# Will this change to a Trainium2 kernel pass its check?

The kernel runs 3 model parts in a row (starcoder3, gmlpb, pe) on the 8 cores of one Trainium2 chip. It is written with Tile and Bass and kept as a source tree under src/, which a build step joins into one file. The check builds it, runs it in the instruction-level simulator with the race detector on, and compares the outputs with a reference. The source before the change passes.

## The change

~~~diff
--- a/src/gmlp/order.py
+++ b/src/gmlp/order.py
@@ -8,25 +8,22 @@
     for b in (0, 1):
         enter.norm_in(s, b, x, ready)
         fill(s, 11 - 2 * b)
-        if b == 0:
-            eplan.load(s, ("w_k", "w_q", "w_v", "w_o", "w_up"), [s.m["wu_over"]])
-        else:
+        if b:
             down.own(s, 0, range(4, 5), s.down_ring, s.act)
         enter.turn(s, b, ring)
         enter.seed(s, b, big)
         fill(s, 2)
         enter.project(s, b, big)
         if b == 0:
-            plan.load_win(s, 1, 1, (0, 1), [s.m["sv"], (s.pe, s.pe.n)])
+            win0_over = (s.pe, s.pe.n)
         else:
-            eplan.load(s, ("w_down",), [s.m["sv"]])
             down.send_rows(s, 0, [s.m["sv"]])
         fill(s, 20)
         gate.mix(s, b, big)
         if b == 0:
-            plan.load_win(s, 1, 1, (2, 3), [s.m["gate"]])
-            plan.load_win(s, 1, 0, range(4), ())
+            eplan.load(s, ("w_k", "w_q", "w_v"), [s.m["gate"], win0_over])
             eplan.load_bias(s)
+            plan.load_wout(s, 1, 1, [s.m["wu_over"]])
             down.settle(s)
             down.send(s, 0, 4, 1, after=s.m["gate"])
         gate.seed(s, b, big, x, ready)
@@ -43,7 +40,10 @@
             down.send(s, 1)
         x = out
     gate.send(s, ready)
-    s.sp.wait(s.m["all1", 0])
+    eplan.load(s, ("w_o",), [s.m["all1", 0]])
+    for j in (4, 5):
+        down.load(s, j)
+    eplan.load(s, ("w_up", "w_down"), ())
     eplan.load_scale(s, s.els, "ls_a", None)
     eplan.load_scale(s, s.elm, "ls_m", None)
     s.m["block1_over"] = [(s.pe, s.pe.n), (s.dve, s.dve.n), (s.act, s.act.n)]
--- a/src/gmlp/plan.py
+++ b/src/gmlp/plan.py
@@ -2,8 +2,8 @@
 from src.common.plan import region
 from src.gmlp.config import N
 def place(s):
-    s.win = [region(s, "E").take(f"win{b}", [128, 2, 4, 1536]) for b in (0, 1)]
-    places = [[("C", 6144), ("C", 12288)], [("E", 24576), ("F", 15360)]]
+    s.win = [region(s, x).take(f"win{b}", [128, 2, 4, 1536]) for b, x in enumerate("EF")]
+    places = [[("C", 6144), ("C", 12288)], [("E", 24576), ("A", 15360)]]
     s.wout = [[region(s, *x).take(f"wout{b}_{h}", [128, 6, 512]) for h, x in enumerate(p)] for b, p in enumerate(places)]
     d = region(s, "D")
     s.wpos_raw = d.take("wpos_raw", [128, 4, 512])
@@ -23,8 +23,8 @@
     assert d.at_ <= d.first + 24 * 1024
     s.bin_rows, s.bout_rows = [s.rows_a, s.rows_c], [s.rows_a[96:97, :512], s.rows_a[96:97, 512:]]
 def load_first(s, after):
-    load_win(s, 0, 1, range(4), ())
-    load_win(s, 0, 0, range(4), after)
+    load_win(s, 0, 1)
+    load_win(s, 0, 0, after)
     load_wout(s, 1, 0)
 def load_wout(s, b, h, after=()):
     mark = s.stream.load(s.wout[b][h], rows(s.ins[N + f"w_out{b}"])[:, 6 * h : 6 * h + 6], after)
@@ -41,11 +41,9 @@
     s.m["gsbs"] = []
     for b in (0, 1):
         s.m["gsbs"] += [st.load(s.gs[b], ins[N + f"g_s{b}"].partition_broadcast(128)), st.load(s.bs[b], ins[N + f"b_s{b}"].partition_broadcast(128))]
-def load_win(s, b, side, ks, after):
-    s.sp.wait(*after)
+def load_win(s, b, side, after=()):
     w = rows(s.ins[N + f"w_in{b}"])[:, :, 1536 * side : 1536 * side + 1536]
-    for k in ks:
-        s.m.setdefault(("win", b, side), []).append(s.stream.load(s.win[b][:, side, k : k + 1], w[:, k : k + 1]))
+    s.m["win", b, side] = s.stream.slices(s.win[b][:, side], w, 2, after)
 def load_wpos1(s):
     s.m["wpos", 1] = s.stream.load(s.wpos_raw, rows(s.ins[N + "w_pos1"]), s.m["pos_turned", 0])
 def load_bias1(s):
--- a/src/pe/plan.py
+++ b/src/pe/plan.py
@@ -4,15 +4,15 @@
 from src.common.plan import region
 from src.pe.config import N, T, D, TILES
 def place(s):
-    f, a, c, d = region(s, "E"), region(s, "A"), region(s, "C", 6144), region(s, "D")
-    s.ew = {n: a.take("e" + n, [128, k, m]) for n, k, m in (("w_k", 8, 128), ("w_q", 8, 128), ("w_v", 8, 128), ("w_o", 8, 128), ("w_up", 8, 512), ("w_down", 4, D))}
+    f, a, c, d, e = region(s, "F"), region(s, "A", 21504), region(s, "C", 6144), region(s, "D"), region(s, "E")
+    s.ew = {n: e.take("e" + n, [128, k, m]) for n, k, m in (("w_k", 8, 128), ("w_q", 8, 128), ("w_v", 8, 128), ("w_o", 8, 128), ("w_up", 8, 512), ("w_down", 4, D))}
     s.all1 = c.take("all1", [128, 4, 512])
     s.emixall = c.take("emixall", [128, 8, T])
     s.els = c.take("els", [128, 128])
-    under = lambda x, name, shape, dtype=F32: region(s, "E", x).take(name, shape, dtype)
+    under = lambda x, name, shape, dtype=F32: region(s, "F", x).take(name, shape, dtype)
     at = a.at_ - a.first
     s.etmp = Ring([region(s, "A", at + 3072 * i).take(f"etmp{i}", [128, 2, T], F32) for i in range(2)])
-    s.ehT, s.eh2 = a.take("ehT", [128, 8, T]), a.take("eh2", [128, 8, T])
+    s.ehT, s.eh2, s.elm = a.take("ehT", [128, 8, T]), a.take("eh2", [128, 8, T]), a.take("elm", [48, D])
     s.erows = under(f.at_ - f.first, "erows", [2, 2, T], BF)
     s.eq, s.ek, s.evT = (f.take(n, [128, T]) for n in ("eq", "ek", "evT"))
     s.ev = f.take("ev", [128, TILES, 128])
@@ -28,7 +28,6 @@
     assert f.at_ - f.first <= 24 * 1024
     s.ejunk = region(s, "F", 24 * 1024 + 1792).take("ejunk", [128, 128])
     s.epart, s.egot, s.y2 = d.take("epart", [128, TILES, D]), d.take("egot", [128, TILES, D]), d.take("y2", [48, D])
-    s.elm = region(s, "F", 21504).take("elm", [48, D])
     s.ebo = region(s, "F", 24 * 1024 + 1536).take("ebo", [1, 128])
     s.all2 = [s.nc.dram_tensor(f"all2_{h}", [T, 512], s.y2.dtype) for h in range(2)]
     s.out1 = s.nc.dram_tensor("out1", [2, 512, 256], s.y2.dtype)
--- a/src/star/down.py
+++ b/src/star/down.py
@@ -8,7 +8,8 @@
     b = region(s, "B")
     s.wd = [b.take(f"wd{j}", [128, 6, 512]) for j in range(6)]
     s.bd80 = region(s, "F", 15360).take("bd80", [80, D])
-    s.part = [region(s, "F", 5120 * (j % SLOTS)).take(f"part{j}", [128, TILES, 512]) for j in range(6)]
+    s.part = [region(s, "C").take("part0", [128, TILES, 512])]
+    s.part += [region(s, "A", 5120 * (j % SLOTS)).take(f"part{j}", [128, TILES, 512]) for j in range(1, 6)]
     s.got = [region(s, "G", s.xown_byte + 4096).take("got0", [128, TILES, 512])]
     s.got += [region(s, x, at).take(f"got{j}", [128, TILES, 512]) for j, x, at in ((1, "B", 0), (2, "B", 6144), (3, "D", 24576), (4, "B", 12288), (5, "D", 14336))]
     s.y0 = region(s, "C").take("y0", [80, D])
@@ -35,7 +36,7 @@
         last = pe.e.matmul(ps, lhsT=s.hid[:, k, t * 128 : (t + 1) * 128], rhs=s.wd[j][:, k], start=k == 0, stop=k == 5)
     done = pe.mark(last)
     def empty():
-        over = (s.m["attention_over"], s.m["part_sent", j - SLOTS] if j >= SLOTS else None)
+        over = (s.m["attention_over"], s.m["part_sent", j - SLOTS] if j > SLOTS else None)
         clock.wait(done, *over)
         out = s.part[j][:, t]
         mark = clock.mark(clock.e.copy(out, ps) if clock is s.act else clock.e.tensor_copy(out, ps))
@@ -59,7 +60,7 @@
     js, first, rows = slice(j * 512, (j + 1) * 512), 16 * tiles[0], 16 * (tiles[-1] + 1)
     res = s.x2s.rearrange("p R f -> p (R f)")[:rows, js]
     b, ps, mark = fold(s, s.got[j], tiles, rows, s.m["got", j], ring, res, s.m["x2b"])
-    clock.wait(mark)
+    clock.wait(mark, *s.m["part_sent", 0])
     out, src = s.y0[first:rows, js], ps[first:]
     done = clock.mark(clock.e.copy(out, src) if clock is s.act else clock.e.tensor_copy(out, src))
     ring.give(b, done)
--- a/src/star/order.py
+++ b/src/star/order.py
@@ -122,10 +122,11 @@
     s.m["attention_over"] = [(s.pe, s.pe.n), (s.dve, s.dve.n), (s.act, s.act.n), (s.pool, s.pool.n), *s.m["mix_read"]]
     ring = B(2, 3, 4)
     s.down_ring = B(5, 6, 7)
+    norm2.turn(s, 2, s.flip_ring)
     for m in range(6):
         _whole(s, up.block(s, 0, m, ring))
-        if m in (1, 3, 5):
-            norm2.turn(s, 2 + m // 2, s.flip_ring)
+        if m in (1, 4):
+            norm2.turn(s, 3 + m // 3, s.flip_ring)
         if m == 1:
             norm2.normalise(s, 4)
     down.send_residual(s)
@@ -143,11 +144,9 @@
     gplan.load_second(s, [(s.pe, s.pe.n)])
     eplan.load_early(s, [(s.act, s.act.n)])
     down.add_bias(s)
-    for j in (2, 3):
-        down.load(s, j)
-    gplan.load_wout(s, 1, 1, [s.m["x2b"]])
-    for j in (4, 5):
-        down.load(s, j)
+    for side in (1, 0):
+        gplan.load_win(s, 1, side, [s.m["x2b"]])
+    down.load(s, 2)
     for m in range(6):
         _whole(s, up.block(s, 2, m, ring))
         if m == 1:
@@ -166,6 +165,7 @@
     s.sp.wait(*up2_over, *s.m["got", 0])
     gplan.load_wpos1(s)
     gplan.load_bias1(s)
+    down.load(s, 3)
     down.own(s, 0, range(4), s.down_ring, s.act)
 def _whole(s, steps):
     for _ in steps:
~~~

## Review

The change moves win1, wout1_1, the e-weights, part0 to part5 and elm between regions E, F, A and C. Which lines of src/ place a tile with region(), and at which region letter and offset?

~~~text
$ grep -rnE 'region\(|\.at_|\.first' src
src/pe/plan.py:7:    f, a, c, d = region(s, "E"), region(s, "A"), region(s, "C", 6144), region(s, "D")
src/pe/plan.py:12:    under = lambda x, name, shape, dtype=F32: region(s, "E", x).take(name, shape, dtype)
src/pe/plan.py:13:    at = a.at_ - a.first
src/pe/plan.py:14:    s.etmp = Ring([region(s, "A", at + 3072 * i).take(f"etmp{i}", [128, 2, T], F32) for i in range(2)])
src/pe/plan.py:16:    s.erows = under(f.at_ - f.first, "erows", [2, 2, T], BF)
src/pe/plan.py:19:    s.espread = under(f.at_ - f.first, "espread", [128, 2, T])
src/pe/plan.py:23:    s.ewide = [None, under(f.at_ - f.first, "ewide1", [128, TILES, 128], BF)]
src/pe/plan.py:28:    assert f.at_ - f.first <= 24 * 1024
src/pe/plan.py:29:    s.ejunk = region(s, "F", 24 * 1024 + 1792).take("ejunk", [128, 128])
src/pe/plan.py:31:    s.elm = region(s, "F", 21504).take("elm", [48, D])
src/pe/plan.py:32:    s.ebo = region(s, "F", 24 * 1024 + 1536).take("ebo", [1, 128])
src/pe/plan.py:35:    g = region(s, "G", 2304, 4864)
src/pe/plan.py:38:    q = region(s, "G", s.xown_byte, s.xown_byte + 4096)
src/pe/plan.py:39:    r = region(s, "G", s.xown_byte + 8192, s.q_byte)
src/schedule.py:29:    g = s.g = region(s, "G")
src/schedule.py:37:    early = s.early = region(s, "B", 28 * 1024)
src/schedule.py:43:    s.q_byte = g.at_ - g.first
src/common/arena.py:23:        self.arena, self.first, self.last, self.at_ = arena, first, last, first
src/common/arena.py:28:        t = self.arena.at(name, self.at_, shape, dtype)
src/common/arena.py:29:        self.at_ += (n + 31) // 32 * 32
src/common/arena.py:30:        assert self.at_ <= self.last, (name, self.at_, self.last)
src/common/arena.py:33:        self.at_ = self.first
src/common/plan.py:12:def region(s, span, first=0, last=None):
src/gmlp/plan.py:5:    s.win = [region(s, "E").take(f"win{b}", [128, 2, 4, 1536]) for b in (0, 1)]
src/gmlp/plan.py:7:    s.wout = [[region(s, *x).take(f"wout{b}_{h}", [128, 6, 512]) for h, x in enumerate(p)] for b, p in enumerate(places)]
src/gmlp/plan.py:8:    d = region(s, "D")
src/gmlp/plan.py:13:    old = region(s, "G", s.xown_byte)
src/gmlp/plan.py:21:    d.at_ = max(d.at_, d.first + 20 * 1024)
src/gmlp/plan.py:23:    assert d.at_ <= d.first + 24 * 1024
src/star/down.py:8:    b = region(s, "B")
src/star/down.py:10:    s.bd80 = region(s, "F", 15360).take("bd80", [80, D])
src/star/down.py:11:    s.part = [region(s, "F", 5120 * (j % SLOTS)).take(f"part{j}", [128, TILES, 512]) for j in range(6)]
src/star/down.py:12:    s.got = [region(s, "G", s.xown_byte + 4096).take("got0", [128, TILES, 512])]
src/star/down.py:13:    s.got += [region(s, x, at).take(f"got{j}", [128, TILES, 512]) for j, x, at in ((1, "B", 0), (2, "B", 6144), (3, "D", 24576), (4, "B", 12288), (5, "D", 14336))]
src/star/down.py:14:    s.y0 = region(s, "C").take("y0", [80, D])
src/star/first.py:7:    f, b, d = region(s, "F"), region(s, "B"), region(s, "D")
src/star/first.py:12:    s.ln_junk = region(s, "D", 18432).take("ln_junk", [128, D])
src/star/norm2.py:9:    t = region(s, "G", 2304, 2304 + 2560)
src/star/norm2.py:15:    s.h2 = region(s, "D").take("h2", [128, TILES, 8, 3, 128])
src/star/up.py:6:    s.wu = region(s, "A").take("wu", [128, 24, 768])
(49 lines in all)
~~~

The grep listed placements of src/ in regions A to G through region() in src/common/plan.py. What are the byte spans of the regions there, and what else does that file define?

~~~text
$ cat -n src/common/plan.py | sed -n '1,80p'
1	from src.common.arena import Region
2	from src.common.kit import KB
3	SPANS = {
4	    "G": (0, 30),
5	    "A": (30, 66),
6	    "B": (66, 102),
7	    "C": (102, 120),
8	    "D": (120, 150),
9	    "E": (150, 180),
10	    "F": (180, 206),
11	}
12	def region(s, span, first=0, last=None):
13	    a, b = SPANS[span]
14	    return Region(s.arena, a * KB + first, a * KB + last if last else b * KB)
~~~

In src/star/order.py the diff moves the loads of win1 and wout1_1. What runs in order around those lines?

~~~text
$ cat -n src/star/order.py | sed -n '105,184p'
105	        if 2 <= u < 17:
106	            attend.turn(s, u - 2, s.flip_ring)
107	        yield
108	def back(s):
109	    B = s.banks.ring
110	    wo = B(0, 1)
111	    for _ in range(5):
112	        next(s.attention)
113	    for t in range(5):
114	        for third, _ in enumerate(out.tile(s, t, wo)):
115	            next(s.attention, None)
116	            if t in (2, 3) and third == 0:
117	                norm2.turn(s, t - 2, s.flip_ring)
118	        norm2.send_stats(s, t)
119	        if t:
120	            norm2.normalise(s, t - 1)
121	    s.preload(ACT.Gelu_apprx_tanh)
122	    s.m["attention_over"] = [(s.pe, s.pe.n), (s.dve, s.dve.n), (s.act, s.act.n), (s.pool, s.pool.n), *s.m["mix_read"]]
123	    ring = B(2, 3, 4)
124	    s.down_ring = B(5, 6, 7)
125	    for m in range(6):
126	        _whole(s, up.block(s, 0, m, ring))
127	        if m in (1, 3, 5):
128	            norm2.turn(s, 2 + m // 2, s.flip_ring)
129	        if m == 1:
130	            norm2.normalise(s, 4)
131	    down.send_residual(s)
132	    for m in range(6):
133	        _whole(s, up.block(s, 1, m, ring))
134	        if m == 0:
135	            up0_over = [(s.pe, s.pe.n)]
136	    s.sp.wait(s.m["h2", 4], *s.m["attention_over"], *(s.m["acc", 1, j] for j in range(3)), s.m["vT", 1], s.m["kv_read", 1])
137	    down.load(s, 0)
138	    down.load_bias(s, ())
139	    gplan.load_wpos0(s, up0_over)
140	    down.load(s, 1)
141	    for h in (0, 1):
142	        gplan.load_wout(s, 0, h)
143	    gplan.load_second(s, [(s.pe, s.pe.n)])
144	    eplan.load_early(s, [(s.act, s.act.n)])
145	    down.add_bias(s)
146	    for j in (2, 3):
147	        down.load(s, j)
148	    gplan.load_wout(s, 1, 1, [s.m["x2b"]])
149	    for j in (4, 5):
150	        down.load(s, j)
151	    for m in range(6):
152	        _whole(s, up.block(s, 2, m, ring))
153	        if m == 1:
154	            for t in range(3):
155	                _whole(s, down.partial(s, 0, t, s.down_ring, (s.dve, s.act)[t % 2]))
156	            down.send(s, 0, 0, 3)
157	    up2_over = [(s.pe, s.pe.n)]
158	    s.bulk = _bulk(s)
159	    fill(s, 24)
160	    down.settle(s)
161	    _whole(s, down.partial(s, 0, 3, s.down_ring, s.dve))
162	    down.send(s, 0, 3, 1)
163	    fill(s, 4)
164	    pos.turn(s, 0, B(1, 2))
165	    fill(s, 5)
166	    s.sp.wait(*up2_over, *s.m["got", 0])
167	    gplan.load_wpos1(s)
168	    gplan.load_bias1(s)
169	    down.own(s, 0, range(4), s.down_ring, s.act)
170	def _whole(s, steps):
171	    for _ in steps:
172	        pass
173	    down.settle(s)
174	def _bulk(s):
175	    for m in range(6):
176	        down.settle(s)
177	        yield from up.block(s, 3, m, s.down_ring)
178	    s.m["wu_over"] = (s.pe, s.pe.n)
179	    for j, t in [(0, 4)] + [(j, t) for j in range(1, 6) for t in range(5)]:
180	        down.settle(s)
181	        yield from down.partial(s, j, t, s.down_ring, s.act)
182	def fill(s, n):
183	    down.settle(s)
184	    for _ in range(n):
~~~

Region A spans kilobytes 30 to 66, B 66 to 102, C 102 to 120, D 120 to 150, E 150 to 180 and F 180 to 206; _bulk() yields up.block(3) and then partials up to j = 5. When are wd, part and got written, read and waited for in src/star/down.py?

~~~text
$ cat -n src/star/down.py | sed -n '1,80p'
1	from src.common.fold import fold
2	from src.common.kit import ALU, rows
3	from src.common.plan import region
4	from src.star.config import N, CHUNKS, TILES, D
5	SLOTS = 3
6	ROWS = ((0, 1), (1, 2), (3, 2), (5, 1))
7	def place(s):
8	    b = region(s, "B")
9	    s.wd = [b.take(f"wd{j}", [128, 6, 512]) for j in range(6)]
10	    s.bd80 = region(s, "F", 15360).take("bd80", [80, D])
11	    s.part = [region(s, "F", 5120 * (j % SLOTS)).take(f"part{j}", [128, TILES, 512]) for j in range(6)]
12	    s.got = [region(s, "G", s.xown_byte + 4096).take("got0", [128, TILES, 512])]
13	    s.got += [region(s, x, at).take(f"got{j}", [128, TILES, 512]) for j, x, at in ((1, "B", 0), (2, "B", 6144), (3, "D", 24576), (4, "B", 12288), (5, "D", 14336))]
14	    s.y0 = region(s, "C").take("y0", [80, D])
15	    s.all0 = [s.nc.dram_tensor(f"all0_{r}", [2 * n, 640, 256], s.y0.dtype) for r, (_, n) in enumerate(ROWS)]
16	def load(s, j, after=()):
17	    s.m["wd", j] = s.stream.load(s.wd[j], rows(s.ins[N + "w_down"])[:, :, 512 * j : 512 * j + 512], after)
18	def load_bias(s, after):
19	    s.m["bd80"] = s.stream.load(s.bd80, s.ins[N + "b_down"].partition_broadcast(80), after)
20	def send_residual(s):
21	    s.m["x2s"] = s.exchange.scatter("x2", s.x2s, s.x2, "R (S p) i f -> S (i p) R f", [s.m["x2", t] for t in range(TILES)])
22	    s.m["residual_sent"] = s.exchange.read
23	def add_bias(s):
24	    x = s.x2s.rearrange("p R f -> p (R f)")
25	    s.dve.wait(s.m["x2s"], s.m["bd80"])
26	    s.m["x2b"] = s.dve.mark(s.dve.e.tensor_tensor(x, x, s.bd80, ALU.add))
27	def partial(s, j, t, ring, clock):
28	    pe = s.pe
29	    c = next(i for i, (f, n) in enumerate(CHUNKS) if f <= t < f + n)
30	    b, ps = ring.take(pe)
31	    pe.wait(s.m["hid", c], s.m["wd", j])
32	    for k in range(6):
33	        if k:
34	            yield
35	        last = pe.e.matmul(ps, lhsT=s.hid[:, k, t * 128 : (t + 1) * 128], rhs=s.wd[j][:, k], start=k == 0, stop=k == 5)
36	    done = pe.mark(last)
37	    def empty():
38	        over = (s.m["attention_over"], s.m["part_sent", j - SLOTS] if j >= SLOTS else None)
39	        clock.wait(done, *over)
40	        out = s.part[j][:, t]
41	        mark = clock.mark(clock.e.copy(out, ps) if clock is s.act else clock.e.tensor_copy(out, ps))
42	        ring.give(b, mark)
43	        s.m["partial", j, t] = mark
44	    s.unsettled = empty
45	    yield
46	def settle(s):
47	    empty, s.unsettled = s.unsettled, None
48	    if empty:
49	        empty()
50	def send(s, j, t0=0, n=TILES, after=None):
51	    marks = [s.m["partial", j, t] for t in range(t0, t0 + n)]
52	    if (j, t0) == (0, 0):
53	        marks.append(s.exchange.signal("free", [s.m["residual_sent"], *s.m["h_read"]]))
54	    tiles = slice(t0, t0 + n)
55	    mark = s.exchange.scatter(f"dn{j}_{t0}", s.got[j][:, tiles], s.part[j][:, tiles], "R (S p) i f -> S (R p) i f", [*marks, after])
56	    s.m.setdefault(("got", j), []).append(mark)
57	    s.m.setdefault(("part_sent", j), []).append(s.exchange.read)
58	def own(s, j, tiles, ring, clock):
59	    js, first, rows = slice(j * 512, (j + 1) * 512), 16 * tiles[0], 16 * (tiles[-1] + 1)
60	    res = s.x2s.rearrange("p R f -> p (R f)")[:rows, js]
61	    b, ps, mark = fold(s, s.got[j], tiles, rows, s.m["got", j], ring, res, s.m["x2b"])
62	    clock.wait(mark)
63	    out, src = s.y0[first:rows, js], ps[first:]
64	    done = clock.mark(clock.e.copy(out, src) if clock is s.act else clock.e.tensor_copy(out, src))
65	    ring.give(b, done)
66	    s.m["folded", j, tiles[0]] = mark
67	    s.m["y0", j] = [*s.m.get(("y0", j), []), done]
68	def send_rows(s, r, after=()):
69	    f, w = ROWS[r]
70	    out = s.all0[r][:, :, :].rearrange("c (i s p) f -> s i p c f", s=8, p=16)
71	    ready = [*(m for j in range(f, f + w) for m in s.m["y0", j]), *after]
72	    s.m["all0", r] = s.exchange.to_root(f"y0_{r}", lambda rank: [(out[rank], s.y0[:, f * 512 : (f + w) * 512])], ready)
~~~

partial() waits for the hid mark of its tile's chunk and the wd mark of j before its matmuls read wd, and own() adds a wait for the part_sent marks of part0, which now lies at C 0 with y0. Whether a partial comes up early depends on the users of s.bulk. Which lines of src/ call fill or use s.stream?

~~~text
$ grep -rnE 'fill\(|bulk|stream|part_sent|slices|wu_over|load_win|load_wout|attention_over|"win"' src
src/pe/order.py:13:    fill(s, 26)
src/pe/order.py:33:            fill(s, 3 if u else 5)
src/pe/order.py:44:            fill(s, 4)
src/pe/order.py:51:    fill(s, 12)
src/pe/order.py:56:    fill(s, 3)
src/pe/order.py:59:    fill(s, 99)
src/pe/plan.py:47:    st, ins = s.stream, s.ins
src/pe/plan.py:51:    s.m["ebd"] = s.stream.load(s.rows_c[96:97, :], s.ins[N + "b_down"].unsqueeze(0))
src/pe/plan.py:55:        s.m["e", n] = s.stream.load(s.ew[n], rows(s.ins[N + n]))
src/pe/plan.py:57:    s.m["e" + name] = s.stream.load(out, s.ins[N + name].partition_broadcast(out.shape[0]), [after])
src/pe/plan.py:61:        s.m["out1"] = s.stream.load(s.out1[c].rearrange("(i p) f -> p i f", p=128), s.all1[:, :, 256 * c : 256 * c + 256], ready)
src/common/stream.py:15:    def slices(self, out, in_, step, after=()):
src/common/state.py:5:from src.common.stream import Stream
src/common/state.py:16:        self.stream = Stream(tc, self.sp)
src/common/consts.py:3:def fill(s, t, value, *cuts):
src/common/consts.py:15:    s.m["ident"] = fill(s, t["ident"], 0.0, (eq, 1.0, 0, [[-1, 128]], 1))
src/common/consts.py:16:    s.m["ones"] = fill(s, t["ones"], 1.0)
src/common/consts.py:17:    s.m["rot_half"] = fill(s, t["rot_half"], 0.0, (eq, -1.0, -64, [[-1, 128]], 1), (eq, 1.0, 64, [[-1, 128]], 1))
src/common/consts.py:18:    s.m["diag"] = fill(s, t["diag"], 0.0, (ge, HIDDEN, 0, [[-1, 128]], 1))
src/common/consts.py:19:    s.m["edge"] = fill(s, t["edge"], 0.0, (gt, HIDDEN, 0, [[1, 128]], -1))
src/gmlp/order.py:10:        fill(s, 11 - 2 * b)
src/gmlp/order.py:12:            eplan.load(s, ("w_k", "w_q", "w_v", "w_o", "w_up"), [s.m["wu_over"]])
src/gmlp/order.py:17:        fill(s, 2)
src/gmlp/order.py:20:            plan.load_win(s, 1, 1, (0, 1), [s.m["sv"], (s.pe, s.pe.n)])
src/gmlp/order.py:24:        fill(s, 20)
src/gmlp/order.py:27:            plan.load_win(s, 1, 1, (2, 3), [s.m["gate"]])
src/gmlp/order.py:28:            plan.load_win(s, 1, 0, range(4), ())
src/gmlp/order.py:34:            fill(s, 4)
src/gmlp/order.py:36:            fill(s, 5)
src/gmlp/order.py:38:            fill(s, 13)
src/gmlp/plan.py:26:    load_win(s, 0, 1, range(4), ())
src/gmlp/plan.py:27:    load_win(s, 0, 0, range(4), after)
src/gmlp/plan.py:28:    load_wout(s, 1, 0)
src/gmlp/plan.py:29:def load_wout(s, b, h, after=()):
src/gmlp/plan.py:30:    mark = s.stream.load(s.wout[b][h], rows(s.ins[N + f"w_out{b}"])[:, 6 * h : 6 * h + 6], after)
src/gmlp/plan.py:33:    return [s.stream.load(out[32 * i : 32 * i + 1, :], b[i * 1024 : (i + 1) * 1024].unsqueeze(0)) for i in range(3)]
src/gmlp/plan.py:35:    s.m["wpos", 0] = s.stream.load(s.wpos_raw, rows(s.ins[N + "w_pos0"]), after)
src/gmlp/plan.py:37:    st, ins = s.stream, s.ins
src/gmlp/plan.py:44:def load_win(s, b, side, ks, after):
src/gmlp/plan.py:48:        s.m.setdefault(("win", b, side), []).append(s.stream.load(s.win[b][:, side, k : k + 1], w[:, k : k + 1]))
(64 lines in all)
~~~

In src/pe/plan.py etmp is placed at a.at_ - a.first, which now begins at zero of A, under part3 and part4. What else does that file place in E, F, A and C?

~~~text
$ cat -n src/pe/plan.py | sed -n '1,75p'
1	from src.common import softmax
2	from src.common.clock import Ring
3	from src.common.kit import BF, F32, rows
4	from src.common.plan import region
5	from src.pe.config import N, T, D, TILES
6	def place(s):
7	    f, a, c, d = region(s, "E"), region(s, "A"), region(s, "C", 6144), region(s, "D")
8	    s.ew = {n: a.take("e" + n, [128, k, m]) for n, k, m in (("w_k", 8, 128), ("w_q", 8, 128), ("w_v", 8, 128), ("w_o", 8, 128), ("w_up", 8, 512), ("w_down", 4, D))}
9	    s.all1 = c.take("all1", [128, 4, 512])
10	    s.emixall = c.take("emixall", [128, 8, T])
11	    s.els = c.take("els", [128, 128])
12	    under = lambda x, name, shape, dtype=F32: region(s, "E", x).take(name, shape, dtype)
13	    at = a.at_ - a.first
14	    s.etmp = Ring([region(s, "A", at + 3072 * i).take(f"etmp{i}", [128, 2, T], F32) for i in range(2)])
15	    s.ehT, s.eh2 = a.take("ehT", [128, 8, T]), a.take("eh2", [128, 8, T])
16	    s.erows = under(f.at_ - f.first, "erows", [2, 2, T], BF)
17	    s.eq, s.ek, s.evT = (f.take(n, [128, T]) for n in ("eq", "ek", "evT"))
18	    s.ev = f.take("ev", [128, TILES, 128])
19	    s.espread = under(f.at_ - f.first, "espread", [128, 2, T])
20	    s.exn = Ring([f.take(f"exn{i}", [128, 512]) for i in range(3)])
21	    s.epT = Ring([f.take(f"epT{i}", [128, TILES, T]) for i in range(2)])
22	    s.e_soft = softmax.rings(f, "esm", T)
23	    s.ewide = [None, under(f.at_ - f.first, "ewide1", [128, TILES, 128], BF)]
24	    s.ehown, s.emix = f.take("ehown", [128, T]), f.take("emix", [128, T])
25	    s.ex2, s.exown = f.take("ex2", [128, TILES, 128]), f.take("exown", [128, TILES, 128])
26	    s.ehid, s.ex2s = f.take("ehid", [128, 4, T]), f.take("ex2s", [48, 8, 128])
27	    s.ehn = Ring([f.take(f"ehn{i}", [128, 128]) for i in range(2)])
28	    assert f.at_ - f.first <= 24 * 1024
29	    s.ejunk = region(s, "F", 24 * 1024 + 1792).take("ejunk", [128, 128])
30	    s.epart, s.egot, s.y2 = d.take("epart", [128, TILES, D]), d.take("egot", [128, TILES, D]), d.take("y2", [48, D])
31	    s.elm = region(s, "F", 21504).take("elm", [48, D])
32	    s.ebo = region(s, "F", 24 * 1024 + 1536).take("ebo", [1, 128])
33	    s.all2 = [s.nc.dram_tensor(f"all2_{h}", [T, 512], s.y2.dtype) for h in range(2)]
34	    s.out1 = s.nc.dram_tensor("out1", [2, 512, 256], s.y2.dtype)
35	    g = region(s, "G", 2304, 4864)
36	    s.ecos, s.esin = g.take("ecos", [128, T]), g.take("esin", [128, T])
37	    s.eraw = [g.take(f"eraw{i}", [128, TILES, 32]) for i in range(2)]
38	    q = region(s, "G", s.xown_byte, s.xown_byte + 4096)
39	    r = region(s, "G", s.xown_byte + 8192, s.q_byte)
40	    s.ewide[0] = r.take("ewide0", [128, TILES, 128])
41	    s.e_rope = [Ring([x.take(f"erope_{n}{i}", [128, T]) for i in range(2)]) for n, x in zip("sab", (q, q, r))]
42	    s.est, s.egot_st, s.etot = q.take("est", [128, TILES, 2], F32), q.take("egot_st", [128, 8, TILES, 2], F32), q.take("etot", [128, TILES, 2], F32)
43	    s.egb, s.egw, s.evals = q.take("egb", [128, 8, 2]), q.take("egw", [128, 4, 2], F32), q.take("evals", [128, TILES, 2], F32)
44	    s.ehilo = q.take("ehilo", [128, TILES, 2, 2])
45	    s.esmall, s.eln = q.take("esmall", [128, 3, TILES], F32), q.take("eln", [128, TILES, 8], F32)
46	def load_early(s, after):
47	    st, ins = s.stream, s.ins
48	    s.m["etab"] = [st.load(r, ins[N + n].rearrange("(p t) w -> p t w", p=128), after) for n, r in zip(("cos", "sin"), s.eraw)]
49	    s.m["ebo"] = st.load(s.ebo, ins[N + "b_o"].unsqueeze(0))
50	def load_bias(s):
51	    s.m["ebd"] = s.stream.load(s.rows_c[96:97, :], s.ins[N + "b_down"].unsqueeze(0))
52	def load(s, names, after):
53	    s.sp.wait(*after)
54	    for n in names:
55	        s.m["e", n] = s.stream.load(s.ew[n], rows(s.ins[N + n]))
56	def load_scale(s, out, name, after):
57	    s.m["e" + name] = s.stream.load(out, s.ins[N + name].partition_broadcast(out.shape[0]), [after])
58	def store_y1(s):
59	    ready = [s.m["all1", 0], s.m["all1", 3]]
60	    for c in range(2):
61	        s.m["out1"] = s.stream.load(s.out1[c].rearrange("(i p) f -> p i f", p=128), s.all1[:, :, 256 * c : 256 * c + 256], ready)
~~~

The list of 40 lines showed fill calls in src/pe/order.py lines 13 to 59. Which steps of that file come while the last partials of star still run?

~~~text
$ cat -n src/pe/order.py | sed -n '1,80p'
1	from src.common import consts
2	from src.common.kit import ACT
3	from src.pe import attend, enter, mlp, out, plan, qkv
4	from src.star import down
5	from src.star.order import fill
6	def run(s):
7	    B = s.banks.ring
8	    own = lambda j, ring: down.own(s, j, range(5), ring, s.act)
9	    consts.build_late(s)
10	    s.preload(ACT.Exp)
11	    qkv.tables(s, B(1, 2))
12	    own(1, s.down_ring)
13	    fill(s, 26)
14	    enter.own_columns(s, s.pid["pool"])
15	    plan.store_y1(s)
16	    down.settle(s)
17	    down.send(s, 2, after=s.m["all1", 0])
18	    down.send(s, 3)
19	    enter.normalise(s, [B(i) for i in (1, 2, 3, 4)])
20	    own(2, s.down_ring)
21	    down.send_rows(s, 1)
22	    big, small = B(1, 2), B(3, 4)
23	    sr, tr, mr = B(0, 2), B(3, 4), B(1)
24	    k, q = qkv.block(s, "w_k", big), qkv.block(s, "w_q", big)
25	    qkv.evacuate(s, "w_k", k, big, small)
26	    v = qkv.block(s, "w_v", big)
27	    qkv.evacuate(s, "w_q", q, big, small)
28	    qkv.evacuate(s, "w_v", v, big, small)
29	    for u in range(9):
30	        if u < 6:
31	            attend.scores(s, u, sr)
32	            attend.start(s, u, sr)
33	            fill(s, 3 if u else 5)
34	        if 1 <= u < 7:
35	            attend.finish(s, u - 1)
36	        if u == 1:
37	            qkv.turn_v(s, small)
38	        if u == 6:
39	            down.settle(s)
40	            down.send(s, 4)
41	        if u in (5, 8):
42	            attend.product(s, (u - 5) // 3, mr)
43	        if u == 7:
44	            fill(s, 4)
45	        if 2 <= u < 8:
46	            attend.turn(s, u - 2, tr)
47	    attend.send(s)
48	    s.preload(ACT.Gelu_apprx_tanh)
49	    own_ring, out_ring = B(0, 1), B(2, 3)
50	    own(3, own_ring)
51	    fill(s, 12)
52	    out.weight_sums(s, B(4))
53	    for t in range(3):
54	        out.tile(s, t, out_ring)
55	    out.send_stats(s)
56	    fill(s, 3)
57	    out.send_x2(s, B(4))
58	    own(4, own_ring)
59	    fill(s, 99)
60	    down.settle(s)
61	    down.send(s, 5)
62	    out.statistics(s, [B(3), B(4)])
63	    down.send_rows(s, 2, [s.m["eh2"]])
64	    mlp.up(s, B(1, 2, 3, 4))
65	    out.send_residual(s)
66	    own(5, own_ring)
67	    down.send_rows(s, 3)
68	    mlp.down(s, B(4, 5, 6, 7))
69	    mlp.own(s, B(1, 2))
~~~

etmp0 and etmp1 now lie at A 0 and A 3072, part3 at A 0 and part4 at A 5120, and order.py lines 17 to 40 send parts 2, 3 and 4. Which lines in src/ take etmp?

~~~text
$ grep -rnE 'etmp|arena|block1_over|elm\b|"eelm|els_|ls_m' src
src/pe/mlp.py:15:        i, tmp = s.etmp.take(dve)
src/pe/mlp.py:23:        s.etmp.give(i, mark)
src/pe/mlp.py:35:            clock.wait(done, *s.m["block1_over"])
src/pe/mlp.py:45:    dve.wait(mark, s.m["els_m"], s.m["ex2s"])
src/pe/mlp.py:48:        m = dve.mark(dve.e.tensor_tensor(s.y2[:, js], ps[64 * j : 64 * j + 48, :], s.elm[:, js], ALU.mult))
src/pe/plan.py:14:    s.etmp = Ring([region(s, "A", at + 3072 * i).take(f"etmp{i}", [128, 2, T], F32) for i in range(2)])
src/pe/plan.py:31:    s.elm = region(s, "F", 21504).take("elm", [48, D])
src/pe/enter.py:8:    s.pool.wait(s.m["all1", 0], s.m["block1_over"])
src/pe/enter.py:12:    dve.wait(s.m["all1", 0], s.m["block1_over"])
src/pe/enter.py:28:    act.wait(s.m["block1_over"])
src/pe/out.py:16:    dve.wait(done, s.m["els_a"], s.m["exown"])
src/schedule.py:16:        s.banks = Banks(s.arena)
src/schedule.py:58:    rest = [t[:] for t in s.arena.placed]
src/schedule.py:61:    done[s.act.sem, s.act.n] = rest + [b[:] for b in s.arena.banks]
src/common/arena.py:22:    def __init__(self, arena, first, last):
src/common/arena.py:23:        self.arena, self.first, self.last, self.at_ = arena, first, last, first
src/common/arena.py:28:        t = self.arena.at(name, self.at_, shape, dtype)
src/common/banks.py:3:    def __init__(self, arena):
src/common/banks.py:4:        self.ap = [b[:, :] for b in arena.banks]
src/common/state.py:2:from src.common.arena import Arena
src/common/state.py:10:        self.arena = Arena(nc, stack)
src/common/plan.py:1:from src.common.arena import Region
src/common/plan.py:14:    return Region(s.arena, a * KB + first, a * KB + last if last else b * KB)
src/build.py:3:The modules import each other as usual, by full path: "from src.common.arena import place", "from src.common import arena".
src/gmlp/order.py:48:    eplan.load_scale(s, s.elm, "ls_m", None)
src/gmlp/order.py:49:    s.m["block1_over"] = [(s.pe, s.pe.n), (s.dve, s.dve.n), (s.act, s.act.n)]
~~~

etmp is taken at src/pe/mlp.py line 15. Where does mlp.py wait before it writes etmp, and do its waits cover the DMA reads of part3 and part4 by the exchange?

~~~text
$ cat -n src/pe/mlp.py | sed -n '1,60p'
1	from src.common.fold import fold_halves
2	from src.common.kit import ALU, ACT
3	from src.pe.config import T, TILES
4	def up(s, ring):
5	    pe, act, dve, blocks = s.pe, s.act, s.dve, []
6	    for m in range(4):
7	        b, ps = ring.take(pe)
8	        pe.wait(s.m["e", "w_up"], s.m["eh2"])
9	        for k in range(8):
10	            last = pe.e.matmul(ps[:, :T], lhsT=s.ew["w_up"][:, k, m * 128 : (m + 1) * 128], rhs=s.eh2[:, k], start=k == 0, stop=k == 7)
11	        blocks.append((b, ps[:, :T], pe.mark(last)))
12	    rstd, shift = s.espread[:, 0], s.espread[:, 1]
13	    dve.wait(*s.m["spread"], s.m["egw"])
14	    for m, (b, ps, done) in enumerate(blocks):
15	        i, tmp = s.etmp.take(dve)
16	        dve.wait(done)
17	        x = dve.mark(dve.e.tensor_tensor(tmp[:, 0], ps, rstd, ALU.mult))
18	        ring.give(b, x)
19	        dve.wait(x)
20	        x = dve.mark(dve.e.scalar_tensor_tensor(tmp[:, 1], shift, s.egw[:, m, 0:1], tmp[:, 0], ALU.mult, ALU.add))
21	        act.wait(x)
22	        mark = act.mark(act.e.activation(s.ehid[:, m], tmp[:, 1], ACT.Gelu_apprx_tanh, bias=s.egw[:, m, 1:2], scale=1.0))
23	        s.etmp.give(i, mark)
24	    s.m["ehid"] = mark
25	def down(s, ring):
26	    pe, marks = s.pe, []
27	    for j in range(2):
28	        for t in range(TILES):
29	            b, ps = ring.take(pe)
30	            pe.wait(s.m["e", "w_down"], s.m["ehid"])
31	            for k in range(4):
32	                last = pe.e.matmul(ps, lhsT=s.ehid[:, k, t * 128 : (t + 1) * 128], rhs=s.ew["w_down"][:, k, j * 512 : (j + 1) * 512], start=k == 0, stop=k == 3)
33	            done = pe.mark(last)
34	            clock = s.dve if t % 2 else s.act
35	            clock.wait(done, *s.m["block1_over"])
36	            out = s.epart[:, t, j * 512 : (j + 1) * 512]
37	            mark = clock.mark(clock.e.copy(out, ps) if clock is s.act else clock.e.tensor_copy(out, ps))
38	            ring.give(b, mark)
39	            marks.append(mark)
40	        s.m["egot", j] = s.exchange.scatter(f"edn{j}", s.egot[:, :, j * 512 : (j + 1) * 512], s.epart[:, :, j * 512 : (j + 1) * 512], "R (S p) i f -> S (R p) i f", marks)
41	def own(s, ring):
42	    dve = s.dve
43	    bias = (s.c["ones"][96:97, :48], s.rows_c[96:97, :], s.m["ebd"])
44	    b, ps, mark = fold_halves(s, s.egot, range(TILES), 512, [s.m["egot", 0], s.m["egot", 1]], ring, bias)
45	    dve.wait(mark, s.m["els_m"], s.m["ex2s"])
46	    for j in range(2):
47	        js = slice(512 * j, 512 * j + 512)
48	        m = dve.mark(dve.e.tensor_tensor(s.y2[:, js], ps[64 * j : 64 * j + 48, :], s.elm[:, js], ALU.mult))
49	        dve.wait(m)
50	        mark = dve.mark(dve.e.tensor_tensor(s.y2[:, js], s.y2[:, js], s.ex2s.rearrange("p R f -> p (R f)")[:, js], ALU.add))
51	        out = s.all2[j][:, :].rearrange("(i s p) f -> s i p f", s=8, p=16)
52	        s.m["all2", j] = s.exchange.to_root(f"y2_{j}", lambda rank: [(out[rank], s.y2[:, js])], [mark])
53	    ring.give(b, m)
~~~

mlp.up writes etmp on dve after waits on spread, egw and the w_up matmuls, and no line of it names part_sent. Which file holds exchange.scatter and its read mark?

~~~text
$ grep -rnE 'self\.read|def (scatter|to_root|signal|gather|send|free)|class Exchange|\.read\b' src
src/pe/attend.py:35:def send(s):
src/pe/out.py:24:def send_stats(s):
src/pe/out.py:26:def send_residual(s):
src/pe/out.py:28:def send_x2(s, ring):
src/common/exchange.py:5:class Exchange:
src/common/exchange.py:20:        self.last[i] = self.read = lane.expect(self.pool.e.remote_dma_broadcast_local_sem_inc)
src/common/exchange.py:22:    def signal(self, name, after=()):
src/common/exchange.py:29:    def gather(self, name, out, in_, pattern, after=(), **sizes):
src/common/exchange.py:31:    def scatter(self, name, out, in_, pattern, after=(), **sizes):
src/common/exchange.py:33:    def to_root(self, name, parts_of, after=()):
src/common/exchange.py:62:        self.last[i] = self.read = lane.expect(most)
src/gmlp/gate.py:31:    s.m["mixed_free"] = [s.exchange.read]
src/gmlp/gate.py:68:def send(s, ready):
src/gmlp/enter.py:58:def send_side(s, b):
src/gmlp/enter.py:66:    s.m["v_sent"] = s.exchange.read
src/star/down.py:20:def send_residual(s):
src/star/down.py:22:    s.m["residual_sent"] = s.exchange.read
src/star/down.py:50:def send(s, j, t0=0, n=TILES, after=None):
src/star/down.py:57:    s.m.setdefault(("part_sent", j), []).append(s.exchange.read)
src/star/down.py:68:def send_rows(s, r, after=()):
src/star/norm2.py:16:def send_stats(s, t):
src/star/norm2.py:38:    s.m["h_read"] = [*s.m.get("h_read", []), s.exchange.read]
src/star/attend.py:60:def send(s, t):
src/star/attend.py:62:    s.m["mix_read"].append(s.exchange.read)
src/star/qkv.py:61:def send_kv(s, p, i, ps, ring):
src/star/qkv.py:70:    s.m["kv_read", p] = s.exchange.read
~~~

The exchange is in src/common/exchange.py with a read mark at lines 20 and 62 and a last mark per lane. How many lanes does it have, and does a later exchange wait for the read mark of an earlier one, so that part3 and part4 are known to be read?

~~~text
$ cat -n src/common/exchange.py | sed -n '1,75p'
1	from concourse.replica_groups import CoreAddress, get_dma_mask_from_physical, logical_to_physical_core_id
2	from src.common.clock import Count
3	LANES = 6
4	ROOT_TOTAL = 96
5	class Exchange:
6	    def __init__(self, tc, pool):
7	        self.tc, self.pool, self.n = tc, pool, 0
8	        self.lanes = [Count(tc, f"sent{i}") for i in range(LANES)]
9	        self.last = [None] * LANES
10	    def _lane(self):
11	        i = self.n % LANES
12	        self.n += 1
13	        self.pool.wait(self.last[i])
14	        return i, self.lanes[i]
15	    def _send(self, name, out, in_, after, sizes, **form):
16	        arrived = Count(self.tc, "x_" + name)
17	        i, lane = self._lane()
18	        self.pool.wait(*after)
19	        self.pool.e.remote_dma_broadcast_einops(out, in_, arrived.sem, lane.sem, sizes=sizes or None, **form)
20	        self.last[i] = self.read = lane.expect(self.pool.e.remote_dma_broadcast_local_sem_inc)
21	        return arrived.expect(16)
22	    def signal(self, name, after=()):
23	        arrived = Count(self.tc, "x_" + name)
24	        i, lane = self._lane()
25	        self.pool.wait(*after)
26	        ins = self.pool.e.remote_sem_update_broadcast(arrived.sem, lane.sem).ins
27	        self.last[i] = lane.expect(ins.local_sem_inc())
28	        return arrived.expect(ins.remote_sem_inc())
29	    def gather(self, name, out, in_, pattern, after=(), **sizes):
30	        return self._send(name, out, in_, after, sizes, repeat=pattern)
31	    def scatter(self, name, out, in_, pattern, after=(), **sizes):
32	        return self._send(name, out, in_, after, sizes, rearrange=pattern)
33	    def to_root(self, name, parts_of, after=()):
34	        n = len(parts_of(0))
35	        return self._direct(name, lambda rank: [(0, out, in_) for out, in_ in parts_of(rank)], 16 * n, ROOT_TOTAL * n, after, True)
36	    def to_group(self, name, parts_of, after=()):
37	        near = lambda rank: [(4 * (rank // 4) + r, out, in_) for out, in_ in parts_of(rank) for r in range(4)]
38	        n = 16 * len(near(0))
39	        return self._direct(name, near, n, n, after, False)
40	    def _direct(self, name, sends_of, most, total, after, to_root):
41	        arrived = Count(self.tc, "x_" + name)
42	        i, lane = self._lane()
43	        local, arrivals = {}, [0] * 8
44	        for arm in self.pool.e.switch_core_id():
45	            for count, n in after:
46	                self.pool.e.wait_ge(count.sem, n)
47	            rank, base = arm.logical % 8, arm.logical - arm.logical % 8
48	            engines = 0
49	            for to, out, in_ in sends_of(rank):
50	                phys = logical_to_physical_core_id(base + to, arm.node_id_4)
51	                peer, mask = CoreAddress.from_physical(phys), get_dma_mask_from_physical(arm.pa.phys, phys)
52	                self.pool.e.remote_dma(out, in_, arrived.sem, lane.sem, peer.pnc, peer.rid, mask)
53	                engines += mask.bit_count()
54	                if rank not in local:
55	                    arrivals[to] += mask.bit_count()
56	            local[rank] = engines
57	            if engines < most:
58	                self.pool.e.nop().then_inc(lane.sem, most - engines)
59	            if to_root and rank:
60	                self.pool.e.nop().then_inc(arrived.sem, total)
61	        assert all(a == total or not a for a in arrivals), arrivals
62	        self.last[i] = self.read = lane.expect(most)
63	        return arrived.expect(total)
~~~

There are 6 lanes, and the pool engine waits for the exchange 6 places earlier before it starts one, and that wait covers part4 if it reaches dve before etmp. send_stats and send_x2 precede own(4) in order.py, so their arrivals do not show that other cores took part4. Which exchanges lie in src/pe between send(4) and mlp.up?

~~~text
$ grep -rnE 'exchange\.|m\["spread"\]|part_sent|def (send|own_columns|normalise|product|finish|turn)\b' src/pe
src/pe/mlp.py:13:    dve.wait(*s.m["spread"], s.m["egw"])
src/pe/mlp.py:40:        s.m["egot", j] = s.exchange.scatter(f"edn{j}", s.egot[:, :, j * 512 : (j + 1) * 512], s.epart[:, :, j * 512 : (j + 1) * 512], "R (S p) i f -> S (R p) i f", marks)
src/pe/mlp.py:52:        s.m["all2", j] = s.exchange.to_root(f"y2_{j}", lambda rank: [(out[rank], s.y2[:, js])], [mark])
src/pe/enter.py:6:def own_columns(s, pid):
src/pe/enter.py:10:def normalise(s, rings):
src/pe/attend.py:13:def finish(s, u):
src/pe/attend.py:15:def turn(s, u, ring):
src/pe/attend.py:23:def product(s, h, ring):
src/pe/attend.py:35:def send(s):
src/pe/attend.py:36:    s.m["emixall"] = s.exchange.gather("emix", s.emixall, s.emix, "R p t -> S p R t", [s.m["emix", h] for h in (0, 1)])
src/pe/out.py:25:    s.m["est"] = s.exchange.gather("est", s.egot_st, s.est, "R p i t -> S p R i t", [s.m["ex2", t] for t in range(TILES)])
src/pe/out.py:27:    s.m["ex2s"] = s.exchange.scatter("ex2", s.ex2s, s.ex2, "R (S p) i f -> S (i p) R f", [s.m["ex2", t] for t in range(TILES)])
src/pe/out.py:39:    s.m["eh2"] = s.exchange.gather("eh", s.eh2, s.ehown, "R p t -> S p R t", [mark])
src/pe/out.py:61:    s.m["spread"] = norm.spread(s, vals, s.ehilo, s.erows, s.espread, rings)
~~~

Exchanges after send(4) are emix, est and eh before own(4), then send(5) and send_rows(2): five after it, so the lane wait of six places comes only with ex2 after mlp.up. By the lines read, etmp in A lies over part3 and part4 with no wait by dve for the part_sent marks of those two before it writes. Does the run report that pair?

## Verdict

1. The change moves part1 to part5 to A at 5120 * (j % 3), part0 to C 0, win1 to F, the pe weights to E. In pe/plan.py, the region a now starts at A 21504 and nothing is taken before line 13, so at is 0: etmp0 lies at A 0 and etmp1 at A 3072. Before, etmp lay at A 24576, under ehT, and part in F.
2. part3 is A 0 to 5120, part4 A 5120 to 10240; etmp1 ends at 6144. send(3) and send(4) read them by DMA.
3. mlp.py lines 13 to 20 wait for spread, egw and the matmuls (eh2), not part_sent.
4. Lanes (exchange.py, LANES 6): after send(4) come emix, est, eh, send(5), send_rows(2), then mlp.up; a wait for send(4) comes with ex2, later. send(3) is waited for by pool at send(5), after eh.
5. own(4) follows send_x2, so eh2 does not show that peers received part4. Ring order through emix and est might count as proof; this is open.
6. Closed: part0 against y0 by part_sent 0; win1 against bd80 by x2b; E weights by gate and win0_over; parts 1 to 5 against wu by PE order.
7. Step 4 weighs most: likely a data race.

Forecast: data race.

## The check

~~~text
tile_stack_starcoder3_gmlpb_pe.py: 39 modules, 1849 lines
E   concourse.bass_interp.WorkerRaceCondition: Worker process crashed during simulation: 1 (exit code 1), 2 (exit code 1), 3 (exit code 1), 4 (exit code 1), 5 (exit code 1), 6 (exit code 1), 7 (exit code 1), 8 (exit code 1)
E   Worker 1 raised bass_rust.RaceCondition: Single-core race (core 0)
E   WRITE(timed_kernel/etmp1_249) without proper synchronization with prior op READ(timed_kernel/part4_205) that updates sent4 to 96, but this WRITE only waited on sent4 >= 80. The prior op reads the source of core 0's remote-DMA group 56: 8 of 8 directions arrived; core 0 semaphore 158: arrival value 2, this WRITE is ordered after 16; core 5 semaphore 158: arrival value 16, this WRITE is ordered after 0; core 6 semaphore 158: arrival value 16, this WRITE is ordered after 0; core 1 semaphore 158: arrival value 16, this WRITE is ordered after 0; core 2 semaphore 158: arrival value 16, this WRITE is ordered after 0; core 4 semaphore 158: arrival value 16, this WRITE is ordered after 0; core 7 semaphore 158: arrival value 16, this WRITE is ordered after 0; core 3 semaphore 158: arrival value 16, this WRITE is ordered after 0 (semaphore values counted in increments since the start of the program).
E   Prior Instruction I-24031 :  PL RemoteDMABroadcastHostgenTriggerAnt wait:S[act]>=184 out=[dt.bfloat16@timed_kernel/got4_211_set:[[2560, 128], [1, 2560]]] in=[dt.bfloat16@timed_kernel/part4_205_set:[[2560, 128], [1, 2560]]] contiguous_bytes=5120 remote_sem=158 remote_sem_name=x_dn4_0 local_sem_update=SyncUpdate(sync_type='semaphore', id=120, ant_name='sent4', update_mode='sem-add-imm', update_value=16, update_reg=None) src_stride_d=4194304 src_stride_i=262144 src_stride_j=0 dst_stride_s=4194304 dst_stride_i=262144 dst_stride_j=0 dim_i=16 dim_j=1 dst_shared=False cce=0 cce_dtype=0 replica_group_size=8 port_peer_only=False  layer=timed_kernel
E   Current Instruction I-27592 : DVE TensorScalarPtr wait:S[dve]>=347 out=[dt.float32@timed_kernel/etmp1_249_set+384:[[768, 128], [1, 384]]] in=[dt.float32@timed_kernel/espread_258_set+384:[[768, 128], [1, 384]], dt.float32@timed_kernel/egw_303_set+2:[[8, 128], [1, 1]], dt.float32@timed_kernel/etmp1_249_set:[[768, 128], [1, 384]]] op0=AluOpType.mult reverse0=False op1=AluOpType.add reverse1=False apply_transpose=False is_tensor_scalar_addr=False is_scalar_tensor_tensor=True is_tensor_tensor_scan=False negate_second_output=False  update:S[dve]++1 layer=timed_kernel
E   Prior READ AP: PhysicalAccessPattern(ap=[[2560, 16], [1, 2560]], offset=0, dtype=dt.bfloat16, dynamic_ap_info=None, memref='timed_kernel/part4_205', memsetref='timed_kernel/part4_205_set', shape_register=None, bass_ap=None)
E   Current WRITE AP: PhysicalAccessPattern(ap=[[768, 128], [1, 384]], offset=384, dtype=dt.float32, dynamic_ap_info=None, memref='timed_kernel/etmp1_249', memsetref='timed_kernel/etmp1_249_set', shape_register=None, bass_ap=None)
E   Shadow view of prior READ:1610
E   Shadow view of current WRITE:2313
E   Prior Instruction Traceback:
E     File "test_sim_stack_starcoder3_gmlpb_pe.py", line 1161, in test_tile_stack_starcoder3_gmlpb_pe
E       _rtest()
E     File "test_sim_stack_starcoder3_gmlpb_pe.py", line 867, in test_tile_stack_starcoder3_gmlpb_pe
E       _ret = tile_stack_starcoder3_gmlpb_pe_kernel(tc, ins, outs)
E     File "src/main.py:16, in tile_stack_starcoder3_gmlpb_pe_kernel
E       schedule__run(tc, {k: whole(v) for k, v in ins.items()}, [whole(o) for o in outs])
E     File "src/schedule.py:24, in schedule__run
E       pe_order__run(s)
E     File "src/pe/order.py:40, in pe_order__run
E       star_down__send(s, 4)
E     File "src/star/down.py:56, in star_down__send
E       mark = s.exchange.scatter(f"dn{j}_{t0}", s.got[j][:, tiles], s.part[j][:, tiles], "R (S p) i f -> S (R p) i f", [*marks, after])
E     File "src/common/exchange.py:32, in scatter
E       return self._send(name, out, in_, after, sizes, rearrange=pattern)
E     File "src/common/exchange.py:19, in _send
E       self.pool.e.remote_dma_broadcast_einops(out, in_, arrived.sem, lane.sem, sizes=sizes or None, **form)
E     File "concourse/bass.py", line 830, in remote_dma_broadcast_einops
E   Current Instruction Traceback:
E     File "test_sim_stack_starcoder3_gmlpb_pe.py", line 1161, in test_tile_stack_starcoder3_gmlpb_pe
E       _rtest()
E     File "test_sim_stack_starcoder3_gmlpb_pe.py", line 867, in test_tile_stack_starcoder3_gmlpb_pe
E       _ret = tile_stack_starcoder3_gmlpb_pe_kernel(tc, ins, outs)
E     File "src/main.py:16, in tile_stack_starcoder3_gmlpb_pe_kernel
E       schedule__run(tc, {k: whole(v) for k, v in ins.items()}, [whole(o) for o in outs])
E     File "src/schedule.py:24, in schedule__run
E       pe_order__run(s)
E     File "src/pe/order.py:64, in pe_order__run
E       pe_mlp__up(s, B(1, 2, 3, 4))
E     File "src/pe/mlp.py:20, in pe_mlp__up
E       x = dve.mark(dve.e.scalar_tensor_tensor(tmp[:, 1], shift, s.egw[:, m, 0:1], tmp[:, 0], common_kit__ALU.mult, common_kit__ALU.add))
E   caused by RuntimeError: in instruction I-27592: OpDebugInfo(OpDebugInfoData { op_name: None, tensorizer_id: None, filename: Some("tile_stack_starcoder3_gmlpb_pe.py"), lineno: Some(1555), bass_funcname: Some("pe_mlp__up"), kernel_name: Some("test_tile_stack_starcoder3_gmlpb_pe:timed_kernel"), 
E   (The other workers' errors are in this exception's `raised`, and on stderr.)
1 failed
~~~

## Finding the cause

The run reports etmp1 written by DVE at mlp.py line 20 without order after send(4)'s read of part4: the write waited for sent4 at 80, and the read raises it to 96. Before the change etmp began where ehT begins. Which lines of src/ write and read ehT?

~~~text
$ grep -rnE 'ehT\b' src
src/pe/plan.py:15:    s.ehT, s.eh2, s.elm = a.take("ehT", [128, 8, T]), a.take("eh2", [128, 8, T]), a.take("elm", [48, D])
src/pe/enter.py:29:    s.m["ehT"] = [None] * 8
src/pe/enter.py:34:            out, src, g, b = s.ehT[:, kk], half(banks[k][1])[:, :384], col(s, N + "g_a", kk), col(s, N + "b_a", kk)
src/pe/enter.py:36:            s.m["ehT"][kk] = e.mark(ins)
src/pe/enter.py:37:        rings[k].give(banks[k][0], s.m["ehT"][k + 4])
src/pe/qkv.py:13:        pe.wait(s.m["ehT"][k])
src/pe/qkv.py:14:        last = pe.e.matmul(ps[:, :T], lhsT=s.ew[name][:, k], rhs=s.ehT[:, k], start=k == 0, stop=k == 7)
~~~

The grep named the users of ehT. Which engines write ehT in src/pe/enter.py, and which waits precede the writes?

~~~text
$ cat -n src/pe/enter.py | sed -n '1,50p'
1	from src.common import norm
2	from src.common.banks import half
3	from src.common.kit import ALU, ACT
4	from src.common.vectors import col
5	from src.pe.config import N, TILES
6	def own_columns(s, pid):
7	    from_ = s.all1[:, 0:TILES, s.ds((pid % 4) * 128, 128)]
8	    s.pool.wait(s.m["all1", 0], s.m["block1_over"])
9	    s.m["exown"] = s.pool.mark(s.pool.e.tensor_copy(s.exown, from_))
10	def normalise(s, rings):
11	    dve, pe, act = s.dve, s.pe, s.act
12	    dve.wait(s.m["all1", 0], s.m["block1_over"])
13	    for t in range(TILES):
14	        last = dve.e.bn_stats(s.eln[:, t, 0:6], s.all1[:, t])
15	    dve.wait(dve.mark(last))
16	    for t in range(TILES):
17	        last = dve.e.bn_aggr(s.eln[:, t, 6:8], s.eln[:, t, 0:6])
18	    norm.rsqrt(s, s.eln[:, :, 7], s.esmall[:, 0], s.esmall[:, 1], [dve.mark(last)])
19	    banks = [r.take(pe) for r in rings]
20	    for t in range(TILES):
21	        slot, xn = s.exn.take(dve)
22	        mark = dve.mark(dve.e.tensor_scalar(xn, s.all1[:, t], s.eln[:, t, 6:7], s.esmall[:, 0, t : t + 1], ALU.subtract, ALU.mult))
23	        pe.wait(mark)
24	        for k in range(4):
25	            last = pe.e.transpose(half(banks[k][1])[:, t * 128 : (t + 1) * 128], xn[:, k * 128 : (k + 1) * 128], s.c["ident"])
26	        done = pe.mark(last)
27	        s.exn.give(slot, done)
28	    act.wait(s.m["block1_over"])
29	    s.m["ehT"] = [None] * 8
30	    for k in range(4):
31	        e = dve if k % 2 else act
32	        e.wait(done)
33	        for kk in (k, k + 4):
34	            out, src, g, b = s.ehT[:, kk], half(banks[k][1])[:, :384], col(s, N + "g_a", kk), col(s, N + "b_a", kk)
35	            ins = act.e.activation(out, src, ACT.Identity, bias=b, scale=g) if e is act else dve.e.tensor_scalar(out, src, g, b, ALU.mult, ALU.add)
36	            s.m["ehT"][kk] = e.mark(ins)
37	        rings[k].give(banks[k][0], s.m["ehT"][k + 4])
~~~

enter.py showed how ehT is filled. Which engine reads it in src/pe/qkv.py, and is each read ahead of the w_up matmuls that dve waits for before etmp?

~~~text
$ cat -n src/pe/qkv.py | sed -n '1,50p'
1	from src.common import rope
2	from src.common.banks import half
3	from src.common.kit import ALU
4	from src.common.vectors import col
5	from src.pe.config import N, SCALE, T, TILES
6	def tables(s, ring):
7	    s.m["etables"] = rope.tables(s, s.eraw, s.m["etab"], TILES, 32, False, s.ewide, ring, (s.ecos, s.esin))
8	def block(s, name, ring):
9	    pe = s.pe
10	    i, ps = ring.take(pe)
11	    pe.wait(s.m["e", name])
12	    for k in (0, 4, 2, 6, 1, 5, 3, 7):
13	        pe.wait(s.m["ehT"][k])
14	        last = pe.e.matmul(ps[:, :T], lhsT=s.ew[name][:, k], rhs=s.ehT[:, k], start=k == 0, stop=k == 7)
15	    return i, ps, pe.mark(last)
16	def evacuate(s, name, acc, ring, rot_ring):
17	    i, ps, ready = acc
18	    dve = s.dve
19	    bias = col(s, N + "b" + name[1:])
20	    dve.wait(ready)
21	    if name == "w_v":
22	        s.m["evT"] = dve.mark(dve.e.tensor_scalar(s.evT, ps[:, :T], bias, None, ALU.add))
23	        ring.give(i, s.m["evT"])
24	        return
25	    slot, q = s.e_rope[0].take(dve)
26	    mark = dve.mark(dve.e.tensor_scalar(q, ps[:, :T], bias, SCALE if name == "w_q" else 1.0, ALU.add, ALU.mult))
27	    ring.give(i, mark)
28	    out = s.eq if name == "w_q" else s.ek
29	    done = rope.apply(s, s.c["rot_pair"], s.m["rot_pair"], q, mark, s.ecos, s.esin, s.m["etables"], out, rot_ring, s.e_rope[1:])
30	    s.e_rope[0].give(slot, done)
31	    s.m[name] = done
32	def turn_v(s, ring):
33	    i, ps = ring.take(s.pe)
34	    s.pe.wait(s.m["evT"])
35	    for t in range(TILES):
36	        last = s.pe.e.transpose(half(ps)[:, t * 128 : (t + 1) * 128], s.evT[:, t * 128 : (t + 1) * 128], s.c["ident"])
37	    done = s.pe.mark(last)
38	    s.act.wait(done)
39	    s.m["ev"] = s.act.mark(s.act.e.copy(s.ev, half(ps)[:, :T].rearrange("p (t f) -> p t f", t=TILES)))
40	    ring.give(i, s.m["ev"])
~~~

qkv.py gave the readers of ehT. What do lines 4 to 16 of the changed src/pe/plan.py hold now, so that the start of etmp can be set to that of ehT?

~~~text
$ cat -n src/pe/plan.py | sed -n '4,18p'
4	from src.common.plan import region
5	from src.pe.config import N, T, D, TILES
6	def place(s):
7	    f, a, c, d, e = region(s, "F"), region(s, "A", 21504), region(s, "C", 6144), region(s, "D"), region(s, "E")
8	    s.ew = {n: e.take("e" + n, [128, k, m]) for n, k, m in (("w_k", 8, 128), ("w_q", 8, 128), ("w_v", 8, 128), ("w_o", 8, 128), ("w_up", 8, 512), ("w_down", 4, D))}
9	    s.all1 = c.take("all1", [128, 4, 512])
10	    s.emixall = c.take("emixall", [128, 8, T])
11	    s.els = c.take("els", [128, 128])
12	    under = lambda x, name, shape, dtype=F32: region(s, "F", x).take(name, shape, dtype)
13	    at = a.at_ - a.first
14	    s.etmp = Ring([region(s, "A", at + 3072 * i).take(f"etmp{i}", [128, 2, T], F32) for i in range(2)])
15	    s.ehT, s.eh2, s.elm = a.take("ehT", [128, 8, T]), a.take("eh2", [128, 8, T]), a.take("elm", [48, D])
16	    s.erows = under(f.at_ - f.first, "erows", [2, 2, T], BF)
17	    s.eq, s.ek, s.evT = (f.take(n, [128, T]) for n in ("eq", "ek", "evT"))
18	    s.ev = f.take("ev", [128, TILES, 128])
~~~

plan.py line 13 gives at the offset inside a, whose first is now A 21504, so at is 0. ehT is written by act and dve, and read by PE in the qkv blocks before mlp.up's matmuls. Does starting etmp again where ehT starts, A 21504, make the kernel pass?

The message names the DVE write of etmp1 (mlp.py line 20) against the DMA read of part4 by send(4): the read raises sent4 to 96, the write is ordered after 80. In pe/plan.py line 7 the change starts region a at A 21504 and takes no weights from it, so line 13, a.at_ - a.first, gives 0, and line 14 puts etmp1 at A 3072 to 6144. The moved part4 holds A 5120 to 10240, hence 1024 shared bytes. mlp.up waits for spread, egw and the matmuls, not part_sent 4, and the lane wait on send(4) comes only with ex2, after mlp.up. Before, etmp shared ehT's bytes, whose readers PE has finished by then.

~~~diff
--- a/src/pe/plan.py
+++ b/src/pe/plan.py
@@ -10,7 +10,7 @@
     s.emixall = c.take("emixall", [128, 8, T])
     s.els = c.take("els", [128, 128])
     under = lambda x, name, shape, dtype=F32: region(s, "F", x).take(name, shape, dtype)
-    at = a.at_ - a.first
+    at = a.at_ - region(s, "A").first
     s.etmp = Ring([region(s, "A", at + 3072 * i).take(f"etmp{i}", [128, 2, T], F32) for i in range(2)])
     s.ehT, s.eh2, s.elm = a.take("ehT", [128, 8, T]), a.take("eh2", [128, 8, T]), a.take("elm", [48, D])
     s.erows = under(f.at_ - f.first, "erows", [2, 2, T], BF)
~~~

etmp0 and etmp1 will cover A 21504 to 27648, which are the bytes of ehT; act and dve wrote ehT before PE read it, and DVE waits for later PE matmuls. The reported race should go, and the kernel likely passes, though races behind it could not show in this run.

~~~text
tile_stack_starcoder3_gmlpb_pe.py: 39 modules, 1849 lines
Relative error of output 0 in the simulator: 5.228e-03
Relative error of output 1 in the simulator: 7.930e-03
Relative error of output 2 in the simulator: 8.590e-03
1 passed
~~~

## Why

In src/pe/plan.py the change starts region a at A 21504 and takes no weights from it, so a.at_ - a.first on line 13 became 0. That put etmp1 at A 3072 to 6144, over the moved part4 at A 5120 to 10240. The first run raised RaceCondition: the DVE write of etmp1 at mlp.py line 20 was ordered after sent4 at 80, while send(4)'s DMA read of part4 raises it to 96. Starting etmp at A 21504, on ehT's bytes, made the check pass. That patch also took etmp off part3, an overlap that the printed message does not name. In these runs, the waits in mlp.up held for etmp over ehT and failed for etmp1 over part4.

Read before the verdict: src/common/plan.py:1-80, src/star/order.py:105-184, src/star/down.py:1-80, src/pe/plan.py:1-75, src/pe/order.py:1-80, src/pe/mlp.py:1-60, src/common/exchange.py:1-75.
